# Will this change to a Trainium2 kernel pass its check?

The kernel runs 3 model parts in a row (granite350, mixerl, yuan) on the 8 cores of one Trainium2 chip. It is written with Tile and Bass and kept as a source tree under src/, which a build step joins into one file. The check builds it, runs it in the instruction-level simulator with the race detector on, and compares the outputs with a reference. The source before the change passes.

## The change

~~~diff
--- a/src/common/arena.py
+++ b/src/common/arena.py
@@ -12,7 +12,7 @@
     "g_y": ((8, 128), BF), "m_y": ((3, 128), BF), "part": ((3, 1024), BF), "parts": ((3, 8, 128), BF),
 }
 GRANITE_FRONT = {
-    "g_x": ((8, 1024), BF), "g_wqkv": ((8, 256), BF), "g_cs": ((8, 2, 32), BF),     "g_rstd": ((8,), F32), "g_junk": ((8, 128), BF), "g_xt": ((2, 8, 128), BF), "g_ss": ((8,), F32), "g_ssg0": ((8, 3), F32), "g_ssg1": ((8, 5), F32), "g_csr": ((2, 32), F32), "g_t1": ((3, 2, 32), F32), "g_t2": ((3, 2, 32), F32),
+    "g_x": ((8, 1024), BF), "g_wqkv": ((8, 256), BF), "g_cs": ((8, 2, 32), BF),     "g_rstd": ((8,), F32), "g_junk": ((8, 128), BF), "g_xt": ((2, 8, 128), BF), "g_ss": ((8,), F32), "g_ssg": ((8, 8), F32), "g_csr": ((2, 32), F32), "g_t1": ((3, 2, 32), F32), "g_t2": ((3, 2, 32), F32),
     "g_qk": ((2, 192), BF), "g_q": ((8, 2, 128), BF), "g_k": ((1024,), BF), "g_v": ((8, 66), BF), "g_nmx": ((2, 2), F32),
     "g_nm": ((2,), BF), "g_p": ((8, 2, 128), BF), "g_rs": ((2,), F32), "g_mixn": ((128,), BF),
 }
--- a/src/common/kit.py
+++ b/src/common/kit.py
@@ -1,11 +1,10 @@
 from types import SimpleNamespace
 from src.common import arena
-from src.common.stream import RING
-def open_kit(tc, ins):
+def open_kit(tc, ins, sets):
     nc = tc.nc
     k = SimpleNamespace(tc=tc, nc=nc, ins=ins, t=arena.open_slab(nc), banks=arena.open_banks(nc))
     k.pe, k.act, k.dve, k.pool = (nc.alloc_semaphore(n) for n in ("pe", "act", "dve", "pool"))
-    k.ring = [nc.alloc_semaphore(f"load{i}") for i in range(RING)]
+    k.load = {name: nc.alloc_semaphore(f"load {name}") for name in sets}
     k.sent, k.told, k.posted = (nc.alloc_semaphore(n) for n in ("sent", "told", "posted"))
     for name in ("mix", "x1", "parts"):
         setattr(k, name + "_in", [nc.alloc_semaphore(f"{name}_in{s}") for s in range(3)])
@@ -14,7 +13,6 @@
     k.y0_in, k.y2_in = ([nc.alloc_semaphore(f"{n}{i}") for i in range(2)] for n in ("y0_in", "y2_in"))
     k.ss_in = [nc.alloc_semaphore(f"ss_in{g}") for g in range(2)]
     k.y1_in, k.h2_in, k.yt_in = (nc.alloc_semaphore(n) for n in ("y1_in", "h2_in", "yt_in"))
-    k.fold, k.end = nc.alloc_semaphore("fold"), nc.alloc_semaphore("end")
-    k.stored = {n: nc.alloc_semaphore(n) for n in ("g_yall0", "g_yall1", "m_yall", "y_yall0", "y_yall1")}
+    k.fold = nc.alloc_semaphore("fold")
     return k
 
--- a/src/common/stream.py
+++ b/src/common/stream.py
@@ -1,9 +1,13 @@
-RING = 8
-def issue(k, n, load):
-    ready, dst, src = load
-    if n >= RING:
-        k.nc.sync.wait_ge(k.ring[n % RING], 16 * (n // RING))
+START, TWO_IN = 24, 3
+def issue(k, load):
+    name, ready, dst, src = load
     if ready:
         k.nc.sync.wait_ge(*ready)
-    k.nc.sync.dma_start(out=dst, in_=src).then_inc(k.ring[n % RING], 16)
+    k.nc.sync.dma_start(out=dst, in_=src).then_inc(k.load[name], 16)
+def pace(k, i, at, loads):
+    if i >= START and (i - START) % TWO_IN < 2:
+        n = (i - START) // TWO_IN * 2 + (i - START) % TWO_IN
+        if n < len(loads):
+            k.nc.sync.wait_ge(k.pe, at[0])
+            issue(k, loads[n])
 
--- a/src/granite350/ffn.py
+++ b/src/granite350/ffn.py
@@ -1,9 +1,7 @@
 from src.common import exchange, parts, pe as group, rms, swiglu
 from src.common.arena import GATE
 from src.common.isa import BF, P
-from src.common.stream import RING
 from src.granite350.config import EPS, HIDDEN, SLOTS, TILES
-from src.granite350.plan import LOAD
 def gate(k, t, at, left):
     nc, m, s = k.nc, k.t, t % SLOTS
     pe = at[0]
@@ -12,8 +10,7 @@
     half_r, scale = m.g_hr[:, t : t + 1], m.g_cc[:, t : t + 1]
     at = rms.gate_scales(k, at, m.g_x1g[:, s, :, 64:65].rearrange("p r o -> p (r o)"), half_r, scale, EPS, landed)
     x = [m.g_x1g[:, s, r, 0:64].bitcast(BF) for r in range(8)]
-    for n in (LOAD["wgu"], LOAD["wgu"] + 1):
-        nc.tensor.wait_ge(k.ring[n % RING], 16 * (n // RING + 1))
+    nc.tensor.wait_ge(k.load["w_gu"], 32)
     nc.tensor.wait_ge(*landed)
     for b, bank, c in ((g, GATE[0], 0), (u, GATE[1], HIDDEN)):
         nc.tensor.wait_ge(*left["bank", bank])
@@ -37,8 +34,7 @@
 def down(k, t, at, left):
     nc, m, s = k.nc, k.t, t % SLOTS
     pe, act, dve, pool = at
-    n = LOAD["wd"]
-    nc.tensor.wait_ge(k.ring[n % RING], 16 * (n // RING + 1))
+    nc.tensor.wait_ge(k.load["w_d"], 16)
     nc.tensor.wait_ge(*left["turned", t])
     banks = GATE[1], GATE[0]
     for half, b in enumerate(banks):
--- a/src/granite350/front.py
+++ b/src/granite350/front.py
@@ -1,15 +1,13 @@
 from src.common import pe as group
 from src.common.arena import FRONT
 from src.common.isa import A, BF, P
-from src.common.stream import RING
-from src.granite350.plan import LOAD, X as LOADS_X
 def turn(k, t, at, left):
     nc, m = k.nc, k.t
     pe, act, dve, pool = at
-    bank, n = FRONT[t % 2], LOADS_X[t]
+    bank = FRONT[t % 2]
     b, to = k.banks[bank][:].bitcast(BF), m.g_xt[:, t % 2].rearrange("p c n -> p (c n)")
     nc.tensor.wait_ge(*left["ident"])
-    nc.tensor.wait_ge(k.ring[n % RING], 16 * (n // RING + 1))
+    nc.tensor.wait_ge(k.load[f"x{t}"], 16)
     nc.tensor.wait_ge(*left["bank", bank])
     group.turn(nc, b, [m.g_x[:, t, c * P : c * P + P] for c in range(8)], m.ident).then_inc(k.pe, 1)
     if t % 2 == 0:
@@ -32,8 +30,7 @@
     group.product(nc, qkv, [(m.g_xt[:, t % 2, c], m.g_wqkv[:, c]) for c in range(8)]).then_inc(k.pe, 1)
     nc.vector.wait_ge(*left["rstd", t])
     if t == 0:
-        for n in (LOAD["cs"], LOAD["cs"] + 1):
-            nc.vector.wait_ge(k.ring[n % RING], 16 * (n // RING + 1))
+        nc.vector.wait_ge(k.load["cs"], 32)
     nc.vector.tensor_scalar(out=m.g_csr[:], in0=m.g_cs[:, t], scalar1=rstd, scalar2=None, op0=A.mult).then_inc(k.dve, 1)
     nc.vector.wait_ge(k.pe, pe + 1)
     nc.vector.tensor_scalar(out=m.g_v[:, t, 0:64], in0=qkv[:, 192:256], scalar1=rstd, scalar2=None, op0=A.mult).then_inc(k.dve, 1)
--- a/src/granite350/output.py
+++ b/src/granite350/output.py
@@ -1,9 +1,7 @@
 from src.common import columns, exchange, pe as group
 from src.common.arena import GATE
 from src.common.isa import A, BF, F, P
-from src.common.stream import RING
 from src.granite350.config import RESIDUAL, SLOTS, TILES
-from src.granite350.plan import LOAD
 def send_mix(k, t, at, left):
     nc, m, s = k.nc, k.t, t % SLOTS
     nc.gpsimd.wait_ge(*left["mix", t])
@@ -15,13 +13,11 @@
     nc, m, s = k.nc, k.t, t % SLOTS
     pe, act, dve, pool = at
     b = k.banks[GATE[0]][:, 0:P]
-    n = LOAD["wo"]
-    nc.tensor.wait_ge(k.ring[n % RING], 16 * (n // RING + 1))
+    nc.tensor.wait_ge(k.load["w_o"], 16)
     nc.tensor.wait_ge(k.mix_in[s], exchange.PIECE * (t // SLOTS + 1))
     nc.tensor.wait_ge(*left["bank", GATE[0]])
     group.product(nc, b, [(m.g_mixg[:, s, r], m.g_wo[:, r]) for r in range(8)]).then_inc(k.pe, 1)
-    n = LOAD["xs"]
-    nc.vector.wait_ge(k.ring[n % RING], 16 * (n // RING + 1))
+    nc.vector.wait_ge(k.load["xs"], 16)
     nc.vector.wait_ge(k.pe, pe + 1)
     nc.vector.scalar_tensor_tensor(out=m.g_x1n[:, t], in0=b, scalar=RESIDUAL, in1=m.g_xs[:, t], op0=A.mult, op1=A.add).then_inc(k.dve, 1)
     nc.vector.wait_ge(k.dve, dve + 1)
--- a/src/granite350/plan.py
+++ b/src/granite350/plan.py
@@ -6,28 +6,24 @@
     "granite350_w_q": (None, ALL), "granite350_w_k": (None, QUADS), "granite350_w_v": (None, QUADS), "granite350_w_o": (None, ALL),
     "granite350_w_gate": (None, ALL), "granite350_w_up": (None, ALL), "granite350_w_down": (ALL, None), "granite350_g_m": (ALL,),
 }
-FIRST = 0
-LOAD = {"xs": 1, "rows": 2, "wqkv": 3, "cs": 9, "wo": 15, "wgu": 18, "wd": 22}
-X = [0, 6, 8, 16, 17, 20, 21, 23]
-ROWS_OF_OTHERS = [7, 11, 12, 13, 14]
-STATS = [(0, 3), (3, 8)]
+STATS = [(0, 1), (1, 3), (3, 8)]
 OUT = [(0, 3), (3, 8)]
-COUNT = 24
+SETS = {"w_qkv": 3, "g_a": 1, "cs": 2, "xs": 1, "rows": 5, "w_o": 1, "w_gu": 2, "w_d": 1, **{f"x{t}": 1 for t in range(8)}}
 def loads(k):
     m = k.t
     g = {n[len("granite350_") :]: v for n, v in k.ins.items() if n.startswith("granite350_")}
     rows = lambda name: g[name].rearrange("(c p) n -> p c n", p=P)
     core = k.nc.sync.partition_id()
-    x = [(m.g_x[:, t], g["x"][t * P : t * P + P]) for t in range(8)]
+    def x(*tiles):
+        return [(f"x{t}", None, m.g_x[:, t], g["x"][t * P : t * P + P]) for t in tiles]
     def row(to, name):
         src = k.ins[name].rearrange("(c p) -> c p", p=P)
-        return m.rows[ROWS[to] : ROWS[to] + src.shape[0], :], src
-    cs = [(m.g_cs[:, :, i], rows(n)) for i, n in enumerate(("cos", "sin"))]
-    out = [x[0], (m.g_xs[:], rows("x")[:, :, bass.ds(core * P, P)]), row("g_a", "granite350_g_a")]
-    out += [(m.g_wqkv[:, :, 0:128], rows("w_q")), (m.g_wqkv[:, :, 128:192], rows("w_k")), (m.g_wqkv[:, :, 192:256], rows("w_v"))]
-    out += [x[1], row("g_m", "granite350_g_m"), x[2], *cs, row("b_tu", "mixerl_b_tu0"), row("b_td", "mixerl_b_td0"), row("b_up", "mixerl_b_c0up"), row("y_g", "yuan_g_m")]
-    out += [(m.g_wo[:], rows("w_o")), x[3], x[4], (m.g_wgu[:, :, 0:256], rows("w_gate")), (m.g_wgu[:, :, 256:512], rows("w_up"))]
-    out += [x[5], x[6], (m.g_wd[:], rows("w_down")), x[7]]
-    assert len(out) == COUNT
-    return out
+        return "g_a" if to == "g_a" else "rows", None, m.rows[ROWS[to] : ROWS[to] + src.shape[0], :], src
+    out = [*x(0), *(("w_qkv", None, m.g_wqkv[:, :, a:b], rows(n)) for n, a, b in (("w_q", 0, 128), ("w_k", 128, 192), ("w_v", 192, 256)))]
+    out += [row("g_a", "granite350_g_a"), *(("cs", None, m.g_cs[:, :, i], rows(n)) for i, n in enumerate(("cos", "sin")))]
+    out += [("xs", None, m.g_xs[:], rows("x")[:, :, bass.ds(core * P, P)]), *x(1, 2)]
+    out += [row(to, n) for to, n in (("g_m", "granite350_g_m"), ("b_tu", "mixerl_b_tu0"), ("b_td", "mixerl_b_td0"), ("b_up", "mixerl_b_c0up"), ("y_g", "yuan_g_m"))]
+    out += [("w_o", None, m.g_wo[:], rows("w_o")), *x(3, 4)]
+    out += [("w_gu", None, m.g_wgu[:, :, a : a + 256], rows(n)) for n, a in (("w_gate", 0), ("w_up", 256))]
+    return out + [*x(5, 6), ("w_d", None, m.g_wd[:], rows("w_down")), *x(7)]
 
--- a/src/granite350/prepare.py
+++ b/src/granite350/prepare.py
@@ -1,17 +1,13 @@
 from src.common import columns
 from src.common.arena import PEAKS
 from src.common.isa import A
-from src.common.stream import RING
-from src.granite350.plan import LOAD, ROWS_OF_OTHERS
 def fold(k, at, left):
     nc, m = k.nc, k.t
     nc.tensor.wait_ge(*left["ident"])
-    n = LOAD["rows"]
-    nc.tensor.wait_ge(k.ring[n % RING], 16 * (n // RING + 1))
+    nc.tensor.wait_ge(k.load["g_a"], 16)
     pe, act, dve, pool = columns.turn(k, 0, k.banks[PEAKS], at)
     left["bank", PEAKS] = (k.dve, dve)
-    for n in range(LOAD["wqkv"], LOAD["wqkv"] + 3):
-        nc.vector.wait_ge(k.ring[n % RING], 16 * (n // RING + 1))
+    nc.vector.wait_ge(k.load["w_qkv"], 48)
     nc.vector.wait_ge(k.dve, dve)
     for c in range(8):
         nc.vector.tensor_scalar(out=m.g_wqkv[:, c], in0=m.g_wqkv[:, c], scalar1=columns.col(k, "g_a", c), scalar2=None, op0=A.mult).then_inc(k.dve, 1)
@@ -19,8 +15,7 @@
     return pe, act, dve + 8, pool
 def others(k, at, left):
     nc = k.nc
-    for n in ROWS_OF_OTHERS:
-        nc.tensor.wait_ge(k.ring[n % RING], 16 * (n // RING + 1))
+    nc.tensor.wait_ge(k.load["rows"], 80)
     nc.tensor.wait_ge(*left["bank", PEAKS])
     at = columns.turn(k, 1, k.banks[PEAKS], at)
     left["columns"] = left["bank", PEAKS] = (k.dve, at[2])
--- a/src/granite350/scales.py
+++ b/src/granite350/scales.py
@@ -1,23 +1,29 @@
 from src.common import exchange, rms
 from src.common.isa import F
-from src.common.stream import RING
 from src.granite350.config import EPS
-from src.granite350.plan import LOAD, STATS
+from src.granite350.plan import STATS
 def squares(k, g, at, left):
     nc, m = k.nc, k.t
     pe, act, dve, pool = at
-    n, (a, b) = LOAD["xs"], STATS[g]
-    nc.scalar.wait_ge(k.ring[n % RING], 16 * (n // RING + 1))
+    a, b = STATS[g]
+    nc.scalar.wait_ge(k.load["x0" if g == 0 else "xs"], 16)
+    if g == 0:
+        nc.scalar.activation(out=m.g_junk[:].rearrange("p t n -> p (t n)"), in_=m.g_x[:, 0], func=F.Square, scale=2.0**-5, accum_out=m.g_ss[:, 0:1]).then_inc(k.act, 1)
+        left["squares"] = (k.act, act + 1)
+        return pe, act + 1, dve, pool
+    nc.scalar.wait_ge(*left["squares"])
     for t in range(a, b):
         nc.scalar.activation(out=m.g_junk[:, t], in_=m.g_xs[:, t], func=F.Square, scale=2.0**-5, accum_out=m.g_ss[:, t : t + 1]).then_inc(k.act, 1)
     nc.gpsimd.wait_ge(k.act, act + b - a)
-    to = (m.g_ssg0, m.g_ssg1)[g]
-    exchange.gather(k, to[:], m.g_ss[:, a:b], k.ss_in[g])
+    exchange.gather(k, m.g_ssg[:, :, a:b], m.g_ss[:, a:b], k.ss_in[g - 1])
     return pe, act + b - a, dve, pool
 def scales(k, g, at, left):
     m, (a, b) = k.t, STATS[g]
-    sums = (m.g_ssg0, m.g_ssg1)[g][:].rearrange("p r t -> p t r")
-    at = rms.scale(k, at, sums, m.g_rstd[:, a:b], EPS, (k.ss_in[g], exchange.PIECE))
+    if g == 0:
+        k.nc.vector.wait_ge(*left["squares"])
+        at = rms.inverse_root(k, at, m.g_ss[:, 0:1], m.g_rstd[:, 0:1], EPS)
+    else:
+        at = rms.scale(k, at, m.g_ssg[:, :, a:b].rearrange("p r t -> p t r"), m.g_rstd[:, a:b], EPS, (k.ss_in[g - 1], exchange.PIECE))
     for t in range(a, b):
         left["rstd", t] = (k.pool, at[3])
     return at
--- a/src/main.py
+++ b/src/main.py
@@ -8,7 +8,7 @@
 def tile_stack_granite350_mixerl_yuan_kernel(tc, ins, outs):
     nc = tc.nc
     with arena.slab_of(nc):
-        k = kit.open_kit(tc, ins)
+        k = kit.open_kit(tc, ins, [*granite_plan.SETS, *mixer_plan.SETS, *yuan_plan.SETS])
         m = k.t
         with tc.tile_critical(name="layers"):
             schedule.run(k)
--- a/src/mixerl/channels.py
+++ b/src/mixerl/channels.py
@@ -1,9 +1,7 @@
 from src.common import columns, exchange, parts, pe as group
 from src.common.arena import HIDDEN, MIXED_UP
 from src.common.isa import A, BF, F, P
-from src.common.stream import RING
 from src.mixerl.config import TILES
-from src.mixerl.plan import LOAD
 def hand_out(k, at, left):
     nc, m = k.nc, k.t
     pe, act, dve, pool = at
@@ -29,9 +27,8 @@
 def up(k, j, at, left):
     nc, m = k.nc, k.t
     pe, act, dve, pool = at
-    n = LOAD["wup"]
     b = k.banks[HIDDEN[j]][:, 0 : TILES * P]
-    nc.tensor.wait_ge(k.ring[n % RING], 16 * (n // RING + 1))
+    nc.tensor.wait_ge(k.load["w_up"], 128)
     nc.tensor.wait_ge(k.h2_in, exchange.PIECE)
     nc.tensor.wait_ge(*left["bank", HIDDEN[j]])
     group.product(nc, b, [(m.m_wup[:, r, j * P : j * P + P], m.m_h2g[:, r]) for r in range(8)]).then_inc(k.pe, 1)
@@ -43,8 +40,7 @@
     nc, m = k.nc, k.t
     pe, act, dve, pool = at
     banks = (MIXED_UP, HIDDEN[0:2], HIDDEN[2:4])[i]
-    n = LOAD["wdn"]
-    nc.tensor.wait_ge(k.ring[n % RING], 16 * (n // RING + 1))
+    nc.tensor.wait_ge(k.load["w_dn"], 128)
     for half, b in enumerate(banks):
         nc.tensor.wait_ge(*left["bank", b])
         for j in range(4):
--- a/src/mixerl/plan.py
+++ b/src/mixerl/plan.py
@@ -1,17 +1,15 @@
 from src.common.isa import P
-from src.granite350 import plan as before
 ALL = ("core_a", "core_b", "hbm")
 SPEC = {f"mixerl_{n}": (ALL,) for n in ("g_t0", "b_t0", "g_c0", "b_c0", "b_c0up", "b_c0down")}
 SPEC |= {"mixerl_w_c0up": (None, ALL), "mixerl_w_c0down": (ALL, None)}
-FIRST = before.FIRST + before.COUNT
-LOAD = {"vec": FIRST, "wtu": FIRST + 5, "wtd": FIRST + 6, "wup": FIRST + 7, "wdn": FIRST + 8}
-COUNT = 9
+SETS = {"vec": 5, "w_tu": 3, "w_td": 2, "w_up": 8, "w_dn": 8}
 def loads(k):
     m = k.t
     g = {n[len("mixerl_") :]: v for n, v in k.ins.items() if n.startswith("mixerl_")}
     rows = lambda name: g[name].rearrange("(c p) n -> p c n", p=P)
-    out = [(m.m_row[0:1, i], g[n].rearrange("(o n) -> o n", o=1)) for i, n in enumerate(("g_t0", "b_t0", "g_c0", "b_c0", "b_c0down"))]
-    out += [(m.m_wtu[:], rows("w_tu0")), (m.m_wtd[:], rows("w_td0")), (m.m_wup[:], rows("w_c0up")), (m.m_wdn[:], rows("w_c0down"))]
-    assert len(out) == COUNT
-    return out
+    out = [("vec", None, m.m_row[0:1, i], g[n].rearrange("(o n) -> o n", o=1)) for i, n in enumerate(("g_t0", "b_t0", "g_c0", "b_c0", "b_c0down"))]
+    out += [("w_tu", None, m.m_wtu[:, c], rows("w_tu0")[:, c]) for c in range(3)]
+    out += [("w_td", None, m.m_wtd[:, c : c + 2], rows("w_td0")[:, c : c + 2]) for c in (0, 2)]
+    out += [("w_up", None, m.m_wup[:, c], rows("w_c0up")[:, c]) for c in range(8)]
+    return out + [("w_dn", None, m.m_wdn[:, c, a : a + 512], rows("w_c0down")[:, c, a : a + 512]) for c in range(4) for a in (0, 512)]
 
--- a/src/mixerl/prepare.py
+++ b/src/mixerl/prepare.py
@@ -1,12 +1,9 @@
 from src.common.arena import PEAKS
 from src.common.isa import P
-from src.common.stream import RING
-from src.mixerl.plan import LOAD
 def spread(k, at, left):
     nc, m = k.nc, k.t
     pe, act, dve, pool = at
-    for n in range(LOAD["vec"], LOAD["vec"] + 5):
-        nc.tensor.wait_ge(k.ring[n % RING], 16 * (n // RING + 1))
+    nc.tensor.wait_ge(k.load["vec"], 80)
     row, vec = (x[:].rearrange("p i n -> p (i n)") for x in (m.m_row, m.m_vec))
     for i, (a, b) in enumerate(((0, 512), (512, 640))):
         bank = k.banks[PEAKS][:, 0 : b - a]
--- a/src/mixerl/tokens.py
+++ b/src/mixerl/tokens.py
@@ -1,14 +1,11 @@
 from src.common import columns, pe as group
 from src.common.arena import HIDDEN, MIXED_UP
 from src.common.isa import A, F, P
-from src.common.stream import RING
 from src.mixerl.config import TILES
-from src.mixerl.plan import LOAD
 def up(k, at, left):
     nc, m = k.nc, k.t
     pe, act, dve, pool = at
-    n = LOAD["wtu"]
-    nc.tensor.wait_ge(k.ring[n % RING], 16 * (n // RING + 1))
+    nc.tensor.wait_ge(k.load["w_tu"], 48)
     for i in range(TILES):
         nc.tensor.wait_ge(*left["h", 0, i])
         for j, b in enumerate(HIDDEN):
@@ -26,9 +23,8 @@
 def down(k, i, at, left):
     nc, m = k.nc, k.t
     pe, act, dve, pool = at
-    n = LOAD["wtd"]
     bank = MIXED_UP[i % 2]
-    nc.tensor.wait_ge(k.ring[n % RING], 16 * (n // RING + 1))
+    nc.tensor.wait_ge(k.load["w_td"], 32)
     nc.tensor.wait_ge(*left["u"])
     nc.tensor.wait_ge(*left["bank", bank])
     b = k.banks[bank][:, 0:P]
--- a/src/order.py
+++ b/src/order.py
@@ -1,6 +1,6 @@
 ORDER = [
-    ("consts",), ("turn", 0), ("prepare",), ("squares", 0), ("scales", 0), ("turn", 1), ("project", 0), ("others",), ("squares", 1), ("project", 1),
-    ("split", 0), ("peak", 0, 0), ("split", 1), ("turn", 2), ("scales", 1), ("row", 0), ("turn", 3), ("peak", 1, 0), ("project", 2), ("weights", 0),
+    ("consts",), ("turn", 0), ("prepare",), ("squares", 0), ("squares", 1), ("scales", 0), ("scales", 1), ("turn", 1), ("project", 0), ("others",), ("squares", 2), ("project", 1),
+    ("split", 0), ("peak", 0, 0), ("split", 1), ("turn", 2), ("scales", 2), ("row", 0), ("turn", 3), ("peak", 1, 0), ("project", 2), ("weights", 0),
     ("norm", 0), ("row", 1), ("split", 2), ("project", 3), ("mix", 0), ("peak", 2, 0), ("send", 0), ("weights", 1), ("norm", 1), ("split", 3),
     ("peak", 2, 1), ("turn", 4), ("mix", 1), ("turn", 5), ("send", 1), ("row", 2), ("resid", 0), ("project", 4), ("rturn", 0), ("peak", 3, 0),
     ("weights", 2), ("norm", 2), ("peak", 3, 1), ("resid", 1), ("project", 5), ("row", 3), ("rturn", 1), ("mix", 2), ("split", 4), ("gate", 0),
--- a/src/schedule.py
+++ b/src/schedule.py
@@ -12,16 +12,13 @@
     "mhand": mixer_finish.hand_over, "msend": mixer_finish.send,
     "fold": fold.fold, "yscale": gate.scales, "ygate": gate.gate, "yhid": gate.hidden, "yturn": gate.turn, "ydn": down.down, "yadd": down.add,
 }
-GAP = 3
 def run(k):
+    for load in granite_plan.loads(k):
+        stream.issue(k, load)
+    later = mixer_plan.loads(k) + yuan_plan.loads(k)
     left = {("bank", b): (k.pe, 0) for b in range(8)}
     at = (0, 0, 0, 0)
-    for n, load in enumerate(granite_plan.loads(k), granite_plan.FIRST):
-        stream.issue(k, n, (None, *load))
-    later = [(None, *load) for load in mixer_plan.loads(k)] + yuan_plan.loads(k)
     for i, (what, *args) in enumerate(order.ORDER):
         at = STEPS[what](k, *args, at, left)
-        if i % GAP == 0 and i // GAP < len(later):
-            k.nc.sync.wait_ge(k.pe, at[0])
-            stream.issue(k, mixer_plan.FIRST + i // GAP, later[i // GAP])
+        stream.pace(k, i, at, later)
 
--- a/src/yuan/down.py
+++ b/src/yuan/down.py
@@ -1,14 +1,11 @@
 from src.common import exchange, parts, pe as group
 from src.common.isa import A, P
-from src.common.stream import RING
 from src.yuan.config import BLOCKS
-from src.yuan.plan import LOAD
 def down(k, i, h, at, left):
     nc, m = k.nc, k.t
     pe, act, dve, pool = at
     banks = (4 * i + 1, 4 * i + 2) if h == 0 else (4 * i + 3, 4 * i)
-    for n in range(LOAD["wd"], LOAD["wd"] + 6):
-        nc.tensor.wait_ge(k.ring[n % RING], 16 * (n // RING + 1))
+    nc.tensor.wait_ge(k.load["wd"], 384)
     nc.tensor.wait_ge(*left["y turned", i])
     for q, b in enumerate(banks):
         cols = slice(h * 1024 + q * 512, h * 1024 + q * 512 + 512)
--- a/src/yuan/fold.py
+++ b/src/yuan/fold.py
@@ -1,21 +1,18 @@
 from src.common import columns
 from src.common.isa import A, F
-from src.common.stream import RING
 from src.yuan.config import HIDDEN
-from src.yuan.plan import LOAD
 def fold(k, c, at, left):
     nc, m = k.nc, k.t
     pe, act, dve, pool = at
     nc.scalar.wait_ge(*left["columns"])
     nc.vector.wait_ge(*left["columns"])
+    nc.scalar.wait_ge(k.load[f"w{c}"], 64)
+    nc.vector.wait_ge(k.load[f"w{c}"], 64)
     for i in range(2):
-        cols, n = slice(i * HIDDEN, i * HIDDEN + HIDDEN), LOAD["w"] + 4 * c + i
-        nc.scalar.wait_ge(k.ring[n % RING], 16 * (n // RING + 1))
+        cols = slice(i * HIDDEN, i * HIDDEN + HIDDEN)
         if c > 0:
             nc.scalar.wait_ge(k.fold, 2 * c - 1 + i)
         nc.scalar.activation(out=m.y_fold[:, i], in_=m.y_w[:, c, cols], func=F.Copy, scale=columns.col(k, "y_g", c)).then_inc(k.act, 1)
-        n += 2
-        nc.vector.wait_ge(k.ring[n % RING], 16 * (n // RING + 1))
         nc.vector.wait_ge(k.act, act + 1 + i)
         nc.vector.scalar_tensor_tensor(out=m.y_w[:, c, cols], in0=m.y_stage[:, c % 2, cols], scalar=columns.col(k, "y_g", 8 + c), in1=m.y_fold[:, i], op0=A.mult, op1=A.add).then_inc(k.fold, 1)
     return pe, act + 2, dve, pool
--- a/src/yuan/plan.py
+++ b/src/yuan/plan.py
@@ -1,11 +1,8 @@
 from src.common.isa import P
-from src.mixerl import plan as before
 from src.yuan.config import BLOCKS, HIDDEN
 ALL = ("core_a", "core_b", "hbm")
 SPEC = {"yuan_w_gate": (None, ALL), "yuan_w_up": (None, ALL), "yuan_w_down": (ALL, None)}
-FIRST = before.FIRST + before.COUNT
-LOAD = {"w": FIRST, "wd": FIRST + 32}
-COUNT = 38
+SETS = {**{f"w{c}": 4 for c in range(8)}, "wd": 24}
 def loads(k):
     m = k.t
     out = []
@@ -13,8 +10,8 @@
         for half, to, row in ((0, m.y_w[:, c], c * P), (1, m.y_stage[:, c % 2], 1024 + c * P)):
             for i, n in enumerate(("yuan_w_gate", "yuan_w_up")):
                 ready = (k.fold, 2 * c - 3 + i) if half and c > 1 else None
-                out.append((ready, to[:, i * HIDDEN : i * HIDDEN + HIDDEN], k.ins[n][row : row + P]))
-    out += [(None, m.y_wd[0:n, j], k.ins["yuan_w_down"][a : a + n]) for j, (a, n) in enumerate(BLOCKS)]
-    assert len(out) == COUNT
+                out.append((f"w{c}", ready, to[:, i * HIDDEN : i * HIDDEN + HIDDEN], k.ins[n][row : row + P]))
+    for j, (a, n) in enumerate(BLOCKS):
+        out += [("wd", None, m.y_wd[0:n, j, b : b + 512], k.ins["yuan_w_down"][a : a + n, b : b + 512]) for b in range(0, 2048, 512)]
     return out
 
~~~

## Review

The diff moves many loads of src/common/stream.py from a ring of 8 semaphores to one semaphore per named set, and reorders them against the steps of src/order.py. The first question is which steps stand at which index in ORDER, since pace issues later loads from index 24 on.

~~~text
$ cat -n src/order.py | sed -n '1,60p'
1	ORDER = [
2	    ("consts",), ("turn", 0), ("prepare",), ("squares", 0), ("scales", 0), ("turn", 1), ("project", 0), ("others",), ("squares", 1), ("project", 1),
3	    ("split", 0), ("peak", 0, 0), ("split", 1), ("turn", 2), ("scales", 1), ("row", 0), ("turn", 3), ("peak", 1, 0), ("project", 2), ("weights", 0),
4	    ("norm", 0), ("row", 1), ("split", 2), ("project", 3), ("mix", 0), ("peak", 2, 0), ("send", 0), ("weights", 1), ("norm", 1), ("split", 3),
5	    ("peak", 2, 1), ("turn", 4), ("mix", 1), ("turn", 5), ("send", 1), ("row", 2), ("resid", 0), ("project", 4), ("rturn", 0), ("peak", 3, 0),
6	    ("weights", 2), ("norm", 2), ("peak", 3, 1), ("resid", 1), ("project", 5), ("row", 3), ("rturn", 1), ("mix", 2), ("split", 4), ("gate", 0),
7	    ("turn", 6), ("peak", 4, 0), ("weights", 3), ("peak", 4, 1), ("norm", 3), ("hturn", 0), ("send", 2), ("split", 5), ("peak", 4, 2), ("resid", 2),
8	    ("down", 0), ("peak", 4, 3), ("rturn", 2), ("mix", 3), ("row", 4), ("gate", 1), ("peak", 5, 0), ("fold", 0), ("project", 6), ("hturn", 1),
9	    ("peak", 5, 1), ("weights", 4), ("split", 6), ("norm", 4), ("peak", 5, 2), ("down", 1), ("peak", 5, 3), ("mix", 4), ("turn", 7), ("row", 5),
10	    ("gate", 2), ("peak", 6, 0), ("project", 7), ("fold", 1), ("send", 3), ("hturn", 2), ("peak", 6, 1), ("send", 4), ("weights", 5), ("add", 1),
11	    ("peak", 6, 2), ("down", 2), ("peak", 6, 3), ("split", 7), ("row", 6), ("norm", 5), ("add", 0), ("peak", 7, 0), ("resid", 3), ("mix", 5),
12	    ("peak", 7, 1), ("resid", 4), ("rturn", 3), ("peak", 7, 2), ("mstat", 0, 1), ("add", 2), ("peak", 7, 3), ("mstat", 0, 0), ("mstat", 0, 2),
13	    ("send", 5), ("weights", 6), ("row", 7), ("norm", 6), ("gate", 3), ("mvec",), ("home", 0), ("mcenter", 0), ("mix", 6), ("mscale", 0), ("weights", 7), ("send", 6),
14	    ("rturn", 4), ("hturn", 3), ("mup",), ("norm", 7), ("mix", 7), ("resid", 5), ("down", 3), ("mdn", 0), ("mdn", 1), ("mstat", 1, 0), ("mdn", 2),
15	    ("send", 7), ("mstat", 1, 1), ("mstat", 1, 2), ("gate", 4), ("hturn", 4), ("mcenter", 1), ("add", 3), ("mscale", 1), ("rturn", 5), ("resid", 6),
16	    ("mout",), ("resid", 7), ("down", 4), ("gate", 5), ("rturn", 6), ("hturn", 5), ("fold", 2), ("rturn", 7), ("add", 4), ("fold", 3), ("fold", 4),
17	    ("mcup", 2), ("mcup", 3), ("fold", 5), ("mcup", 0), ("mcup", 1), ("mcdn", 0), ("mcdn", 1), ("gate", 6), ("mbias",), ("madd", 0), ("fold", 6),
18	    ("msend", 0), ("down", 5), ("madd", 1), ("mhand", 0), ("hturn", 6), ("mcdn", 2), ("msend", 1), ("down", 6), ("mhand", 1), ("gate", 7),
19	    ("hturn", 7), ("madd", 2), ("msend", 2), ("down", 7), ("add", 6), ("add", 5), ("fold", 7), ("add", 7), ("home", 1), ("yscale", 0), ("ygate", 0, 0),
20	    ("ygate", 0, 1), ("yhid", 0, 0), ("yhid", 0, 1), ("yscale", 1), ("ygate", 1, 1), ("yturn", 0), ("ygate", 1, 0), ("yhid", 1, 1), ("yhid", 1, 0),
21	    ("ydn", 0, 0), ("yturn", 1), ("ydn", 0, 1), ("ydn", 1, 0), ("yadd", 0, 0), ("ydn", 1, 1), ("yadd", 0, 1), ("yadd", 1, 0), ("yadd", 1, 1),
22	]
~~~

The order shows ORDER in 20 lines, with fold 0 on line 8 and the mixer steps from line 12 on. The diff replaces g_ssg0 and g_ssg1 by g_ssg, and loads later tiles at new moments. The question is where src/common/arena.py places g_ssg, m_wup, m_wdn, m_wtu, y_w, y_stage and y_wd, and who else lies there.

~~~text
$ cat -n src/common/arena.py | sed -n '1,75p'
1	from types import SimpleNamespace
2	from src.common.isa import BANK, BF, F32, P
3	CONSTS = {
4	    "ident": ((128,), BF), "mask": ((128,), BF), "mask_t": ((2, 128), BF), "ones": ((128,), F32), "neg": ((128,), F32),
5	    "onesb": ((128,), BF), "negb": ((128,), BF), "half": ((8,), F32), "rows": ((128,), BF), "cols": ((60,), F32),
6	}
7	GRANITE_W = {"g_wo": ((8, 128), BF), "g_wgu": ((8, 512), BF), "g_wd": ((2, 1024), BF)}
8	MIXER_W = {"m_wtu": ((3, 512), BF), "m_wtd": ((4, 384), BF), "m_wup": ((8, 512), BF), "m_wdn": ((4, 1024), BF), "m_row": ((5, 128), BF), "m_vec": ((5, 128), BF)}
9	YUAN_W = {"y_w": ((8, 1376), BF), "y_wd": ((6, 2048), BF), "y_stage": ((2, 1376), BF), "y_fold": ((2, 688), F32)}
10	KEPT = {
11	    "m_bs": ((2, 3, 6), F32), "m_bg": ((2, 3, 8, 6), F32), "g_yall0": ((8, 384), BF), "g_yall1": ((8, 640), BF),
12	    "g_y": ((8, 128), BF), "m_y": ((3, 128), BF), "part": ((3, 1024), BF), "parts": ((3, 8, 128), BF),
13	}
14	GRANITE_FRONT = {
15	    "g_x": ((8, 1024), BF), "g_wqkv": ((8, 256), BF), "g_cs": ((8, 2, 32), BF),     "g_rstd": ((8,), F32), "g_junk": ((8, 128), BF), "g_xt": ((2, 8, 128), BF), "g_ss": ((8,), F32), "g_ssg0": ((8, 3), F32), "g_ssg1": ((8, 5), F32), "g_csr": ((2, 32), F32), "g_t1": ((3, 2, 32), F32), "g_t2": ((3, 2, 32), F32),
16	    "g_qk": ((2, 192), BF), "g_q": ((8, 2, 128), BF), "g_k": ((1024,), BF), "g_v": ((8, 66), BF), "g_nmx": ((2, 2), F32),
17	    "g_nm": ((2,), BF), "g_p": ((8, 2, 128), BF), "g_rs": ((2,), F32), "g_mixn": ((128,), BF),
18	}
19	GRANITE_FFN = {
20	    "g_xs": ((8, 128), BF), "g_mix": ((8, 128), BF), "g_mixg": ((3, 8, 128), BF), "g_x1n": ((8, 128), F32), "g_x1b": ((2, 128), BF),
21	    "g_junk1": ((8, 128), BF), "g_x1": ((8, 65), F32), "g_x1g": ((3, 8, 65), F32), "g_hr": ((8,), F32), "g_cc": ((8,), F32),
22	    "g_th": ((256,), F32), "g_tmp": ((256,), F32), "g_hid": ((256,), BF), "g_hidt": ((2, 128), BF),
23	}
24	MIXER = {
25	    "m_mv": ((3, 2), F32), "m_rs": ((3,), F32), "m_h": ((3, 128), F32), "m_hb": ((3, 128), BF),
26	    "m_u": ((4, 128), BF), "m_x2": ((3, 128), F32), "m_h2t": ((384,), BF), "m_h2g": ((8, 384), BF), "m_hid": ((4, 384), BF),
27	    "m_yall": ((3, 8, 128), BF), "m_junk": ((2, 128), BF), "y_t": ((130,), F32), "y_g": ((8, 130), F32),
28	}
29	YUAN = {
30	    "y_hr": ((2,), F32), "y_cc": ((2,), F32), "y_th": ((2, 688), F32), "y_tmp": ((2, 688), F32), "y_hid": ((2, 688), BF),
31	    "y_hidt": ((2, 6, 128), BF), "y_y": ((2, 2, 128), BF), "y_yall0": ((2, 8, 128), BF), "y_yall1": ((2, 8, 128), BF),
32	}
33	LAYOUT = [
34	    ("consts", CONSTS, None), ("granite_w", GRANITE_W, None), ("mixer_w", MIXER_W, None), ("yuan_w", YUAN_W, None), ("kept", KEPT, None),
35	    ("front", GRANITE_FRONT, None), ("ffn", GRANITE_FFN, None), ("mixer", MIXER, "front"), ("yuan", YUAN, "ffn"),
36	]
37	SIZE = {BF: 2, F32: 4}
38	FRONT, PEAKS, WEIGHTS, MIXED, GATE = (0, 1), 2, (3, 4), 5, (6, 7)
39	HIDDEN, MIXED_UP = (0, 1, 2, 3), (4, 5)
40	def bytes_of(shape, dtype):
41	    n = SIZE[dtype]
42	    for d in shape:
43	        n *= d
44	    return (n + 31) // 32 * 32
45	def offsets():
46	    base, end, out = {}, 0, {}
47	    for region, tensors, on in LAYOUT:
48	        at = base[region] = end if on is None else base[on]
49	        for name, (shape, dtype) in tensors.items():
50	            out[name] = at
51	            at += bytes_of(shape, dtype)
52	        end = max(end, at)
53	    return out, end
54	def slab_of(nc):
55	    return nc.sbuf_tensor("slab", [P, offsets()[1] // 4], F32)
56	def open_slab(nc):
57	    table, size = offsets()
58	    start = nc.sbuf_base - size
59	    assert start % 32 == 0
60	    return SimpleNamespace(
61	        **{name: nc.alloc_sbuf_tensor_at(name, [P, *shape], dtype, offset=start + table[name])
62	           for _, tensors, _ in LAYOUT for name, (shape, dtype) in tensors.items()})
63	def open_banks(nc):
64	    return [nc.alloc_psum_tensor(f"bank{i}", [P, BANK], F32) for i in range(8)]
~~~

The arena gives granite_w, mixer_w and yuan_w regions of their own, while the mixer region lies on front; g_ssg0 plus g_ssg1 take 96 + 160 = 256 bytes, like g_ssg. Shared bytes are no new hazard there. Hazards: a step that needs a later load before index 24 (spread waits for vec); leftover users of removed names; the semaphore total. From the hunk of src/mixerl/prepare.py: who calls spread, and are end or stored still used?

~~~text
$ grep -rnE 'spread|m_vec|k\.end|\.stored|g_ssg|nc\.sync|inverse_root|range\(RING' src
src/main.py:22:            nc.sync.dma_start(out=outs[0].rearrange("(t p) (r d) -> p r t d", p=128, r=8)[:, :, a:b], in_=tiles[:].rearrange("p r (t d) -> p r t d", d=128))
src/main.py:23:        nc.sync.dma_start(out=outs[1].rearrange("(t p) d -> p t d", p=128), in_=m.m_yall[:].rearrange("p t r d -> p t (r d)"))
src/main.py:25:            nc.sync.dma_start(out=outs[2][i * 128 : i * 128 + 128], in_=tiles[:].rearrange("p h r d -> p (h r d)"))
src/schedule.py:10:    "mvec": mixer_prepare.spread, "mstat": norm.stats, "mcenter": norm.center, "mscale": norm.scale, "mup": tokens.up, "mdn": tokens.down,
src/schedule.py:25:            k.nc.sync.wait_ge(k.pe, at[0])
src/common/parts.py:5:def spread(k, q, at, banks, left):
src/common/kit.py:8:    k.ring = [nc.alloc_semaphore(f"load{i}") for i in range(RING)]
src/common/kit.py:17:    k.fold, k.end = nc.alloc_semaphore("fold"), nc.alloc_semaphore("end")
src/common/kit.py:18:    k.stored = {n: nc.alloc_semaphore(n) for n in ("g_yall0", "g_yall1", "m_yall", "y_yall0", "y_yall1")}
src/common/arena.py:8:MIXER_W = {"m_wtu": ((3, 512), BF), "m_wtd": ((4, 384), BF), "m_wup": ((8, 512), BF), "m_wdn": ((4, 1024), BF), "m_row": ((5, 128), BF), "m_vec": ((5, 128), BF)}
src/common/arena.py:15:    "g_x": ((8, 1024), BF), "g_wqkv": ((8, 256), BF), "g_cs": ((8, 2, 32), BF),     "g_rstd": ((8,), F32), "g_junk": ((8, 128), BF), "g_xt": ((2, 8, 128), BF), "g_ss": ((8,), F32), "g_ssg0": ((8, 3), F32), "g_ssg1": ((8, 5), F32), "g_csr": ((2, 32), F32), "g_t1": ((3, 2, 32), F32), "g_t2": ((3, 2
src/common/stream.py:5:        k.nc.sync.wait_ge(k.ring[n % RING], 16 * (n // RING))
src/common/stream.py:7:        k.nc.sync.wait_ge(*ready)
src/common/stream.py:8:    k.nc.sync.dma_start(out=dst, in_=src).then_inc(k.ring[n % RING], 16)
src/common/rms.py:2:def inverse_root(k, at, x, out, eps):
src/common/rms.py:15:    return inverse_root(k, (pe, act, dve + 1, pool), out, out, eps)
src/granite350/plan.py:20:    core = k.nc.sync.partition_id()
src/granite350/ffn.py:47:    at = parts.spread(k, parts.GRANITE[t], (pe + 2, act, dve, pool), banks, left)
src/granite350/scales.py:14:    to = (m.g_ssg0, m.g_ssg1)[g]
src/granite350/scales.py:19:    sums = (m.g_ssg0, m.g_ssg1)[g][:].rearrange("p r t -> p t r")
src/mixerl/norm.py:22:    rms.inverse_root(k, (pe, act, dve + 3, pool), m.m_mv[:, :, 1], m.m_rs[:], EPS)
src/mixerl/norm.py:23:    nc.vector.wait_ge(*left["m_vec"])
src/mixerl/norm.py:25:        nc.vector.scalar_tensor_tensor(out=m.m_h[:, i], in0=block(k, n)[:, i], scalar=m.m_mv[:, i, 0:1], in1=m.m_vec[:, 2 * n], op0=A.subtract, op1=A.mult).then_inc(k.dve, 1)
src/mixerl/norm.py:35:        nc.vector.scalar_tensor_tensor(out=m.m_hb[:, i], in0=m.m_h[:, i], scalar=m.m_rs[:, i : i + 1], in1=m.m_vec[:, 2 * n + 1], op0=A.mult, op1=A.add).then_inc(k.dve, 1)
src/mixerl/channels.py:26:    nc.vector.tensor_tensor(out=m.m_x2[:], in0=m.m_x2[:], in1=m.m_vec[:, 4:5].broadcast_to([P, TILES, P]), op=A.add).then_inc(k.dve, 1)
src/mixerl/channels.py:55:    return parts.spread(k, parts.MIXER[i], (pe + 2, act, dve, pool), banks, left)
src/mixerl/prepare.py:5:def spread(k, at, left):
src/mixerl/prepare.py:10:    row, vec = (x[:].rearrange("p i n -> p (i n)") for x in (m.m_row, m.m_vec))
src/mixerl/prepare.py:18:    left["m_vec"] = (k.dve, dve + 2)
src/yuan/down.py:17:    return parts.spread(k, parts.YUAN[2 * i + h], (pe + 2, act, dve, pool), banks, left)
~~~

src/schedule.py:10 makes spread the step mvec, which ORDER holds on line 13, and the grep found no user of k.end or k.stored outside kit.py. The fold hunk of src/granite350/prepare.py transposes rows after waiting for ident and, of the loads, only for g_a. The question is what the rest of that file does with rows and others.

~~~text
$ cat -n src/granite350/prepare.py | sed -n '1,60p'
1	from src.common import columns
2	from src.common.arena import PEAKS
3	from src.common.isa import A
4	from src.common.stream import RING
5	from src.granite350.plan import LOAD, ROWS_OF_OTHERS
6	def fold(k, at, left):
7	    nc, m = k.nc, k.t
8	    nc.tensor.wait_ge(*left["ident"])
9	    n = LOAD["rows"]
10	    nc.tensor.wait_ge(k.ring[n % RING], 16 * (n // RING + 1))
11	    pe, act, dve, pool = columns.turn(k, 0, k.banks[PEAKS], at)
12	    left["bank", PEAKS] = (k.dve, dve)
13	    for n in range(LOAD["wqkv"], LOAD["wqkv"] + 3):
14	        nc.vector.wait_ge(k.ring[n % RING], 16 * (n // RING + 1))
15	    nc.vector.wait_ge(k.dve, dve)
16	    for c in range(8):
17	        nc.vector.tensor_scalar(out=m.g_wqkv[:, c], in0=m.g_wqkv[:, c], scalar1=columns.col(k, "g_a", c), scalar2=None, op0=A.mult).then_inc(k.dve, 1)
18	    left["w_qkv"] = (k.dve, dve + 8)
19	    return pe, act, dve + 8, pool
20	def others(k, at, left):
21	    nc = k.nc
22	    for n in ROWS_OF_OTHERS:
23	        nc.tensor.wait_ge(k.ring[n % RING], 16 * (n // RING + 1))
24	    nc.tensor.wait_ge(*left["bank", PEAKS])
25	    at = columns.turn(k, 1, k.banks[PEAKS], at)
26	    left["columns"] = left["bank", PEAKS] = (k.dve, at[2])
27	    return at
~~~

The listing shows that fold and others both call columns.turn. The question is which rows of the tile columns.turn reads for index 0 and for index 1, and which engines write cols, as the five loads of the set rows may still be running.

~~~text
$ cat -n src/common/columns.py | sed -n '1,50p'
1	from src.common.isa import BF
2	ROWS = {"g_a": 0, "g_m": 32, "b_tu": 33, "b_td": 37, "b_up": 40, "y_g": 44}
3	GROUPS = [(0, 8), (32, 60)]
4	COUNT = 60
5	def turn(k, g, bank, at):
6	    nc, m = k.nc, k.t
7	    pe, act, dve, pool = at
8	    a, b = GROUPS[g]
9	    turned = bank[:].bitcast(BF)[:, 0 : b - a]
10	    nc.tensor.transpose(turned, m.rows[a:b, :], m.ident[a:b, a:b]).then_inc(k.pe, 1)
11	    nc.vector.wait_ge(k.pe, pe + 1)
12	    nc.vector.tensor_copy(m.cols[:, a:b], turned).then_inc(k.dve, 1)
13	    return pe + 1, act, dve + 1, pool
14	def col(k, name, i=0):
15	    return k.t.cols[:, ROWS[name] + i : ROWS[name] + i + 1]
~~~

The grep placed inverse_root at src/common/rms.py:2 and line 15. The new scales step calls it directly for tile 0. The question is which engines it uses, which waits it carries, and how scale waits for the gathered sums.

~~~text
$ cat -n src/common/rms.py | sed -n '1,50p'
1	from src.common.isa import A, X
2	def inverse_root(k, at, x, out, eps):
3	    nc = k.nc
4	    pe, act, dve, pool = at
5	    nc.vector.tensor_scalar(out=out, in0=x, scalar1=eps, scalar2=None, op0=A.add).then_inc(k.dve, 1)
6	    nc.gpsimd.wait_ge(k.dve, dve + 1)
7	    nc.gpsimd.tensor_tensor(out=out, in0=out, in1=k.t.half[:, 0 : out.shape[1]], op=A.pow).then_inc(k.pool, 1)
8	    return pe, act, dve + 1, pool + 1
9	def scale(k, at, sums, out, eps, landed):
10	    nc = k.nc
11	    pe, act, dve, pool = at
12	    nc.vector.wait_ge(*landed)
13	    nc.vector.tensor_reduce(out=out, in_=sums, axis=X, op=A.add).then_inc(k.dve, 1)
14	    nc.vector.wait_ge(k.dve, dve + 1)
15	    return inverse_root(k, (pe, act, dve + 1, pool), out, out, eps)
16	def gate_scales(k, at, sums, half_r, scale_u, eps, landed):
17	    pe, act, dve, pool = scale(k, at, sums, half_r, 4 * eps, landed)
18	    k.nc.gpsimd.wait_ge(k.pool, pool)
19	    k.nc.gpsimd.tensor_scalar(out=scale_u, in0=half_r, scalar1=half_r, scalar2=2.0, op0=A.mult, op1=A.mult).then_inc(k.pool, 1)
20	    return pe, act, dve, pool + 1
~~~

columns.turn reads rows 0 to 8 for index 0 and 32 to 60 for index 1, so loads into the other rows do not meet g_a; that hazard is closed. inverse_root makes gpsimd read half after a wait on dve only. The hunk of scales.py calls exchange.gather: how does it count arrivals?

~~~text
$ cat -n src/common/exchange.py | sed -n '1,75p'
1	PIECE, CREDIT = 16, 16
2	def gather(k, out, mine, landed, pattern="R p f -> S p R f", **sizes):
3	    sent = k.nc.gpsimd.remote_dma_broadcast_einops(out, mine, remote_sem=landed, local_sem=k.sent, repeat=pattern, sizes=sizes or None)
4	    assert sent.ins.remote_sem_inc() == PIECE
5	def scatter(k, out, mine, landed):
6	    sent = k.nc.gpsimd.remote_dma_broadcast_einops(out, mine, remote_sem=landed, local_sem=k.sent, rearrange="R p (S f) -> S p R f")
7	    assert sent.ins.remote_sem_inc() == PIECE
8	def credit(k, sem):
9	    given = k.nc.gpsimd.remote_sem_update_broadcast(remote_sem=sem, local_sem=k.told)
10	    assert given.ins.remote_sem_inc() == CREDIT
~~~

rms.py lines 5 to 7 showed gpsimd reading half. The question is which lines write half, which read g_x, g_xs and g_rstd, and which lines still use the ring.

~~~text
$ grep -rnE 'm\.half|t\.half|m\.ident\b|g_x\[|g_x\b[^"]*bitcast|m\.g_xs|g_junk\[|m\.g_rstd|LOAD\b|\.ring|sem_clear|clear\(|m\.rows|"ident"|"squares"' src
src/schedule.py:7:    "consts": consts.emit, "prepare": prepare.fold, "others": prepare.others, "squares": scales.squares, "scales": scales.scales, "turn": front.turn, "project": front.project, "split": front.split,
src/common/kit.py:8:    k.ring = [nc.alloc_semaphore(f"load{i}") for i in range(RING)]
src/common/arena.py:4:    "ident": ((128,), BF), "mask": ((128,), BF), "mask_t": ((2, 128), BF), "ones": ((128,), F32), "neg": ((128,), F32),
src/common/stream.py:5:        k.nc.sync.wait_ge(k.ring[n % RING], 16 * (n // RING))
src/common/stream.py:8:    k.nc.sync.dma_start(out=dst, in_=src).then_inc(k.ring[n % RING], 16)
src/common/rms.py:7:    nc.gpsimd.tensor_tensor(out=out, in0=out, in1=k.t.half[:, 0 : out.shape[1]], op=A.pow).then_inc(k.pool, 1)
src/common/consts.py:12:    nc.vector.memset(t.half[:], -0.5).then_inc(k.dve, 1)
src/common/consts.py:23:    left["ident"], left["masks"], left["operands"] = (k.pool, pool + 1), (k.pool, pool + 4), (k.dve, dve + 7)
src/common/columns.py:10:    nc.tensor.transpose(turned, m.rows[a:b, :], m.ident[a:b, a:b]).then_inc(k.pe, 1)
src/order.py:2:    ("consts",), ("turn", 0), ("prepare",), ("squares", 0), ("scales", 0), ("turn", 1), ("project", 0), ("others",), ("squares", 1), ("project", 1),
src/granite350/output.py:6:from src.granite350.plan import LOAD
src/granite350/output.py:18:    n = LOAD["wo"]
src/granite350/output.py:19:    nc.tensor.wait_ge(k.ring[n % RING], 16 * (n // RING + 1))
src/granite350/output.py:23:    n = LOAD["xs"]
src/granite350/output.py:24:    nc.vector.wait_ge(k.ring[n % RING], 16 * (n // RING + 1))
src/granite350/output.py:26:    nc.vector.scalar_tensor_tensor(out=m.g_x1n[:, t], in0=b, scalar=RESIDUAL, in1=m.g_xs[:, t], op0=A.mult, op1=A.add).then_inc(k.dve, 1)
src/granite350/output.py:41:    group.turn(nc, b, [m.g_x1b[:, t % 2]], m.ident).then_inc(k.pe, 1)
src/granite350/front.py:5:from src.granite350.plan import LOAD, X as LOADS_X
src/granite350/front.py:11:    nc.tensor.wait_ge(*left["ident"])
src/granite350/front.py:12:    nc.tensor.wait_ge(k.ring[n % RING], 16 * (n // RING + 1))
src/granite350/front.py:14:    group.turn(nc, b, [m.g_x[:, t, c * P : c * P + P] for c in range(8)], m.ident).then_inc(k.pe, 1)
src/granite350/front.py:29:    rstd = m.g_rstd[:, t : t + 1]
src/granite350/front.py:35:        for n in (LOAD["cs"], LOAD["cs"] + 1):
src/granite350/front.py:36:            nc.vector.wait_ge(k.ring[n % RING], 16 * (n // RING + 1))
src/granite350/front.py:59:    group.turn(nc, bank, [m.g_qk[:, t % 2, h * 64 : h * 64 + 64] for h in range(3)], m.ident).then_inc(k.pe, 1)
src/granite350/plan.py:10:LOAD = {"xs": 1, "rows": 2, "wqkv": 3, "cs": 9, "wo": 15, "wgu": 18, "wd": 22}
src/granite350/plan.py:21:    x = [(m.g_x[:, t], g["x"][t * P : t * P + P]) for t in range(8)]
src/granite350/plan.py:24:        return m.rows[ROWS[to] : ROWS[to] + src.shape[0], :], src
src/granite350/plan.py:26:    out = [x[0], (m.g_xs[:], rows("x")[:, :, bass.ds(core * P, P)]), row("g_a", "granite350_g_a")]
src/granite350/ffn.py:6:from src.granite350.plan import LOAD
src/granite350/ffn.py:15:    for n in (LOAD["wgu"], LOAD["wgu"] + 1):
src/granite350/ffn.py:16:        nc.tensor.wait_ge(k.ring[n % RING], 16 * (n // RING + 1))
src/granite350/ffn.py:32:    group.turn(nc, b, [m.g_hid[:, j * P : j * P + P] for j in range(2)], m.ident).then_inc(k.pe, 1)
src/granite350/ffn.py:40:    n = LOAD["wd"]
src/granite350/ffn.py:41:    nc.tensor.wait_ge(k.ring[n % RING], 16 * (n // RING + 1))
src/granite350/prepare.py:5:from src.granite350.plan import LOAD, ROWS_OF_OTHERS
src/granite350/prepare.py:8:    nc.tensor.wait_ge(*left["ident"])
src/granite350/prepare.py:9:    n = LOAD["rows"]
src/granite350/prepare.py:10:    nc.tensor.wait_ge(k.ring[n % RING], 16 * (n // RING + 1))
src/granite350/prepare.py:13:    for n in range(LOAD["wqkv"], LOAD["wqkv"] + 3):
(76 lines in all)
~~~

The output holds 40 of 76 lines, so not each reader and writer is seen. consts.py:12 writes half on vector, rms.py:6 orders gpsimd behind vector. The old loop bounded loads through the ring; the change drops that bound and allocates one semaphore per set. The question from the kit hunk is how many semaphores open_kit takes before and after the change.

~~~text
$ cat -n src/common/kit.py | sed -n '1,22p'
1	from types import SimpleNamespace
2	from src.common import arena
3	from src.common.stream import RING
4	def open_kit(tc, ins):
5	    nc = tc.nc
6	    k = SimpleNamespace(tc=tc, nc=nc, ins=ins, t=arena.open_slab(nc), banks=arena.open_banks(nc))
7	    k.pe, k.act, k.dve, k.pool = (nc.alloc_semaphore(n) for n in ("pe", "act", "dve", "pool"))
8	    k.ring = [nc.alloc_semaphore(f"load{i}") for i in range(RING)]
9	    k.sent, k.told, k.posted = (nc.alloc_semaphore(n) for n in ("sent", "told", "posted"))
10	    for name in ("mix", "x1", "parts"):
11	        setattr(k, name + "_in", [nc.alloc_semaphore(f"{name}_in{s}") for s in range(3)])
12	        setattr(k, name + "_ok", [nc.alloc_semaphore(f"{name}_ok{s}") for s in range(3)])
13	    k.stat_in = [nc.alloc_semaphore(f"stat_in{n}") for n in range(2)]
14	    k.y0_in, k.y2_in = ([nc.alloc_semaphore(f"{n}{i}") for i in range(2)] for n in ("y0_in", "y2_in"))
15	    k.ss_in = [nc.alloc_semaphore(f"ss_in{g}") for g in range(2)]
16	    k.y1_in, k.h2_in, k.yt_in = (nc.alloc_semaphore(n) for n in ("y1_in", "h2_in", "yt_in"))
17	    k.fold, k.end = nc.alloc_semaphore("fold"), nc.alloc_semaphore("end")
18	    k.stored = {n: nc.alloc_semaphore(n) for n in ("g_yall0", "g_yall1", "m_yall", "y_yall0", "y_yall1")}
19	    return k
~~~

The diff adds a set for each of x0 to x7 and w0 to w7. The question is where lib/concourse sets how many semaphores a kernel may allocate.

~~~text
$ grep -rnE 'def alloc_semaphore|(NUM|MAX|num|max)_?[A-Za-z_]*(SEM|sem)[a-z]*\b.*=|free_sem|[Oo]ut of sem|max_outstanding|kernel_sem|sem.*range\([0-9]' lib/concourse
(library or docs, not printed)
~~~

kit.py takes 51 semaphores (4+8+3+18+2+4+2+3+2+5); the change takes 67: the ring's 8 become 16+5+9 = 30, and end with stored, 6, go. The last grep pointed to lib/concourse/bass_core_rust.pyi line 803 and lines 1111 and 1551 for range and allocation. Does the text at line 803 give the size of the range?

~~~text
$ cat -n lib/concourse/bass_core_rust.pyi | sed -n '785,825p'
(library or docs, not printed)
~~~

The other open hazard is the bound on loads in flight on the sync queue, which the ring gave before. Which pages of docs name a semaphore total or a limit of outstanding DMAs on one queue?

~~~text
$ grep -rnE '[0-9]+ (kernel )?(hardware )?semaphores|semaphores? (ids?|range)|in flight|outstanding|queue depth|ring (is )?full|out of semaphores' docs
(library or docs, not printed)
~~~

The pyi line 803 gives only a signature, so the usable semaphore range stays open; docs/SKILL.md:55 gives 256 semaphores per core. Line 152 of docs/trainium-docs/engines/05-dma-engines.md says that with two DMAs in flight on one semaphore, a wait for the count up to the earlier one can pass before that one has fully landed. The question left is whether the check confirms that the full-set waits and the new order hold.

## Verdict

1. The change replaces the ring of 8 (kit.py:8, stream.py:5) by one semaphore per set, splits later loads and takes tile 0's rstd from a local full-row sum.
2. Shared counts: in the hunks each wait asks its set's full total (w_qkv 48, rows 80, w_up 128, w{c} 64, wd 384 = 24 x 16), so no partial sum can meet it.
3. Deadlock: w0 is loads 26 to 29, the last at index 24 + 14 x 3 + 1 = 67, before fold 0 at 69; w1 ends at 73, before fold 1 at 85. The stage load of w{c} waits for fold c-2, which needs its own set, the columns and the fold before it. mvec, the reader of vec, stands on order.py line 13. No cycle was found.
4. Rows: columns.py:3 and 10 read 0 to 8 for g_a and 32 to 60 for the rest; other rows may still land.
5. Tile 0: scalar waits for x0, vector waits for squares, gpsimd waits for dve (rms.py:6); half is written on vector (consts.py:12). The scale 2^-5 squared divides by 1024 columns.
6. Memory: g_ssg takes the 256 bytes of its predecessors. The mixer region later reuses g_x; the new scalar read is ordered ahead of later vector work by the squares wait. Transitive order for remote writers is likely, but was not read.
7. Semaphores: 51 become 67; 256 exist, the kernel's range is open. The bound on loads in flight is also open. Both likely hold.

Forecast: passes.

## The check

~~~text
tile_stack_granite350_mixerl_yuan.py: 36 modules, 997 lines
Relative error of output 0 in the simulator: 1.579e-03
Relative error of output 1 in the simulator: 3.311e-03
Relative error of output 2 in the simulator: 4.403e-03
1 passed
~~~

## What the pass rests on

The changed kernel passed with relative errors of at most 4.403e-03, so the open points on semaphore range and loads in flight did not stop it. The full-set total carries the new design, since loads of one set share one semaphore. Does the check refuse a wait of src/granite350/prepare.py that asks for 32 of the 48 increments of w_qkv?

The wait for 48 on w_qkv guards the in-place scaling of g_wqkv on vector against the loads of w_q, w_k and w_v, which share one semaphore and add 16 each. Only the full total proves that the three have landed. With 32, increments of different loads can meet the wait, and vector can read and overwrite columns that a load still writes. The race detector should stop the run at this wait with a semaphore race, or at g_wqkv with a data race.

~~~diff
--- a/src/granite350/prepare.py
+++ b/src/granite350/prepare.py
@@ -7,7 +7,7 @@
     nc.tensor.wait_ge(k.load["g_a"], 16)
     pe, act, dve, pool = columns.turn(k, 0, k.banks[PEAKS], at)
     left["bank", PEAKS] = (k.dve, dve)
-    nc.vector.wait_ge(k.load["w_qkv"], 48)
+    nc.vector.wait_ge(k.load["w_qkv"], 32)
     nc.vector.wait_ge(k.dve, dve)
     for c in range(8):
         nc.vector.tensor_scalar(out=m.g_wqkv[:, c], in0=m.g_wqkv[:, c], scalar1=columns.col(k, "g_a", c), scalar2=None, op0=A.mult).then_inc(k.dve, 1)
~~~

The build should pass. The simulator likely stops with SemaphoreRace on the semaphore of w_qkv, because increments of three loads can meet the wait for 32 in different ways.

~~~text
tile_stack_granite350_mixerl_yuan.py: 36 modules, 997 lines
E   concourse.bass_interp.WorkerRaceCondition: Worker process crashed during simulation: 1 (exit code 1), 2 (exit code 1), 3 (exit code 1), 4 (exit code 1), 5 (exit code 1), 6 (exit code 1), 7 (exit code 1), 8 (exit code 1)
E   Worker 1 raised bass_rust.SemaphoreRace: DVE (I-245) waits for semaphore $105 load w_qkv >= 32, which can be met by SP (I-186) (incremented it to 16), SP (I-187) (incremented it to 32) and also by SP (I-187) (incremented it to 32), SP (I-188) (incremented it to 48): on hardware the wait may pass after either.
E   (The other workers' errors are in this exception's `raised`, and on stderr.)
1 failed
~~~

## Why

In the changed kernel the three loads of w_qkv add 16 each to one semaphore, and the vector engine waits for 48 in src/granite350/prepare.py before it scales g_wqkv in place. That kernel passed. With only this wait lowered to 32, worker 1 raised SemaphoreRace: increments of I-186 and I-187, or of I-187 and I-188, could meet it. The runs isolate this wait, not the other sets, the new order, tile 0's local sum or the dropped ring.

In these runs load waits held where their count could be reached only after every load counted up to it had landed, by a set's full total, and the wait that two of three loads could meet failed.

Read before the verdict: src/order.py:1-60, src/common/arena.py:1-75, src/granite350/prepare.py:1-60, src/common/columns.py:1-50, src/common/rms.py:1-50, src/common/exchange.py:1-75, src/common/kit.py:1-22, lib/concourse/bass_core_rust.pyi:785-825.
